# Will this change to a Trainium2 kernel pass its check?

The kernel runs 3 model parts in a row (siglip, confl, internlm) on the 8 cores of one Trainium2 chip. It is written with Tile and Bass and kept as a source tree under src/, which a build step joins into one file. The check builds it, runs it in the instruction-level simulator with the race detector on, and compares the outputs with a reference. The source before the change passes.

## The change

~~~diff
--- /dev/null
+++ b/src/common/order.py
@@ -0,0 +1,7 @@
+def sems(e, stage, *names):
+    return [e.tc.alloc_semaphore(f"{stage}_{n}") for n in names]
+def aps(*tensors):
+    return [t[:] for t in tensors]
+def banks(e, *numbers):
+    return [e.A.bank[b][:] for b in numbers]
+
--- a/src/siglip/norm_in.py
+++ b/src/siglip/norm_in.py
@@ -1,25 +1,56 @@
 from concourse import mybir
+from src.common.order import aps, banks, sems
 from src.siglip.config import EPS, K
 OP, AF = mybir.AluOpType, mybir.ActivationFunctionType
 def norm_in(e):
     nc, s, A = e.nc, e.sg, e.A
-    st = s.small[:, 0:18].rearrange("p (a b) -> p a b", a=3)
-    for t in range(4):
-        mv, rstd, nmr = s.small[:, 20 + 4 * t : 22 + 4 * t], s.small[:, 22 + 4 * t : 23 + 4 * t], s.small[:, 23 + 4 * t : 24 + 4 * t]
+    dv, po, ac, pe = sems(e, "sg_in", "dv", "po", "ac", "pe")
+    def stat(t):
+        st = s.small[:, 18 * (t % 2) : 18 * (t % 2) + 18].rearrange("p (a b) -> p a b", a=3)
         for j in range(3):
-            nc.vector.bn_stats(st[:, j, :], s.xin[:, t, j * 384 : (j + 1) * 384])
-        nc.vector.bn_aggr(mv, s.small[:, 0:18])
-        nc.vector.tensor_scalar(rstd, mv[:, 1:2], EPS, None, op0=OP.add)
-        nc.gpsimd.tensor_tensor(rstd, rstd, e.c.mhalf[:, 0:1], OP.pow)
-        nc.vector.scalar_tensor_tensor(nmr, mv[:, 0:1], -1.0, rstd, op0=OP.mult, op1=OP.mult)
-        nc.scalar.activation(s.xn[:, t, :], s.xin[:, t, :], AF.Identity, bias=nmr, scale=rstd)
-    for k in range(K):
-        ps = A.bf(k % 4, 4, 128)
+            op = nc.vector.bn_stats(st[:, j, :], s.xin[:, t, j * 384 : (j + 1) * 384])
+        op.then_inc(dv, 1)
+    def col(t, n):
+        return s.small[:, 40 + 4 * t + n : 41 + 4 * t + n]
+    done = {
+        (dv, 4 * 4 + 5): aps(s.xin, s.small, s.cols, s.hT),
+        (ac, 4 + 4): aps(s.xn, s.hT, s.xin, s.small, s.cols),
+        (po, 4): aps(e.c.mhalf, s.small),
+        (pe, 5): aps(s.xn, e.c.ident_b),
+    }
+    done[(dv, 4 * 4 + 5)] += banks(e, 0, 1, 2, 3, 4)
+    done[(ac, 4 + 4)] += banks(e, 0, 1, 2, 3, 4)
+    with e.tc.tile_critical(done=done):
+        stat(0)
         for t in range(4):
-            nc.tensor.transpose(ps[:, t, :], s.xn[:, t, k * 128 : (k + 1) * 128], e.c.ident_b[:])
-        src, g, b = ps.rearrange("p t f -> p (t f)"), s.cols[:, k : k + 1], s.cols[:, 9 + k : 10 + k]
-        if k % 2:
-            nc.scalar.activation(s.hT[:, k, :], src, AF.Identity, bias=b, scale=g)
-        else:
-            nc.vector.tensor_scalar(s.hT[:, k, :], src, g, b, op0=OP.mult, op1=OP.add)
+            mv = s.small[:, 40 + 4 * t : 42 + 4 * t]
+            nc.vector.wait_ge(dv, 4 * t + 1)
+            nc.vector.bn_aggr(mv, s.small[:, 18 * (t % 2) : 18 * (t % 2) + 18]).then_inc(dv, 1)
+            nc.vector.wait_ge(dv, 4 * t + 2)
+            nc.vector.tensor_scalar(col(t, 2), col(t, 1), EPS, None, op0=OP.add).then_inc(dv, 1)
+            nc.gpsimd.wait_ge(dv, 4 * t + 3)
+            nc.gpsimd.tensor_tensor(col(t, 3), col(t, 2), e.c.mhalf[:, 0:1], OP.pow).then_inc(po, 1)
+            if t < 3:
+                st = s.small[:, 18 * ((t + 1) % 2) : 18 * ((t + 1) % 2) + 18].rearrange("p (a b) -> p a b", a=3)
+                for j in range(3):
+                    nc.vector.bn_stats(st[:, j, :], s.xin[:, t + 1, j * 384 : (j + 1) * 384])
+            nc.vector.wait_ge(po, t + 1)
+            nc.vector.scalar_tensor_tensor(col(t, 2), col(t, 0), -1.0, col(t, 3), op0=OP.mult, op1=OP.mult).then_inc(dv, 2 if t < 3 else 1)
+            nc.scalar.wait_ge(dv, 4 * t + 4)
+            nc.scalar.activation(s.xn[:, t, :], s.xin[:, t, :], AF.Identity, bias=col(t, 2), scale=col(t, 3)).then_inc(ac, 1)
+            nc.tensor.wait_ge(ac, t + 1)
+            for k in range(K):
+                ps = A.bf(k // 2, 2, 4, 128)[:, k % 2, t, :]
+                op = nc.tensor.transpose(ps, s.xn[:, t, k * 128 : (k + 1) * 128], e.c.ident_b[:])
+                if t == 3 and (k % 2 or k == K - 1):
+                    op.then_inc(pe, 1)
+        for k in range(K):
+            src = A.bf(k // 2, 2, 512)[:, k % 2, :]
+            g, b = s.cols[:, k : k + 1], s.cols[:, 9 + k : 10 + k]
+            if k % 2:
+                nc.scalar.wait_ge(pe, k // 2 + 1)
+                nc.scalar.activation(s.hT[:, k, :], src, AF.Identity, bias=b, scale=g).then_inc(ac, 1)
+            else:
+                nc.vector.wait_ge(pe, k // 2 + 1)
+                nc.vector.tensor_scalar(s.hT[:, k, :], src, g, b, op0=OP.mult, op1=OP.add).then_inc(dv, 1)
 
~~~

## Review

The change puts norm_in into one tile_critical with four semaphores. Which files of src/ use norm_in, tile_critical, the small tile or the bank tiles?

~~~text
$ grep -rnE 'norm_in|tile_critical|\.small|\.bank|def bf|sg_in|alloc_semaphore' src
src/schedule.py:3:from src.siglip import attn as sg_attn, ffn as sg_ffn, load as sg_load, norm_in, proj as sg_proj, qkv as sg_qkv
src/schedule.py:9:    norm_in.norm_in(e)
src/internlm/attn.py:13:    new, mx, nm, total, d = (s.small[:, a : a + 2] for a in (8, 10, 12, 14, 16))
src/internlm/qkv.py:6:    ssq = s.small[0:64, 0:2]
src/internlm/qkv.py:35:    nc.vector.tensor_reduce(s.small[:, 8:10], s.t1[:, 0:2, :], axis=mybir.AxisListType.X, op=OP.add)
src/common/arena.py:22:        self.bank = [nc.alloc_psum_tensor(f"bank{i}", [128, 512], F32) for i in range(8)]
src/common/arena.py:31:        return view(self.bank[b][:], shape)
src/common/arena.py:32:    def bf(self, b, *shape):
src/common/arena.py:33:        return view(self.bank[b][:].bitcast(BF), shape)
src/confl/attn.py:9:    attn.scores(nc, e.c, e.A, q, k, SCALE, PAD, s.P, s.PT, s.small[:, 0:8], [0, 1, 2], [3, 4])
src/confl/attn.py:10:    den = s.small[:, 16:32].rearrange("p (s h) -> p s h", s=8)
src/siglip/norm_in.py:4:def norm_in(e):
src/siglip/norm_in.py:6:    st = s.small[:, 0:18].rearrange("p (a b) -> p a b", a=3)
src/siglip/norm_in.py:8:        mv, rstd, nmr = s.small[:, 20 + 4 * t : 22 + 4 * t], s.small[:, 22 + 4 * t : 23 + 4 * t], s.small[:, 23 + 4 * t : 24 + 4 * t]
src/siglip/norm_in.py:11:        nc.vector.bn_aggr(mv, s.small[:, 0:18])
src/siglip/attn.py:7:    attn.scores(e.nc, e.c, e.A, q, k, SCALE, 0, s.P, s.PT, s.small[:, 40:48], [0, 1, 2], [3, 4])
src/siglip/attn.py:8:    den = s.small[:, 64:80].rearrange("p (s h) -> p s h", s=8)
~~~

The first grep showed norm_in called at src/schedule.py line 9 and the bank tensors allocated at src/common/arena.py line 22. Which pages in docs describe the section, its done argument and allocated semaphores?

~~~text
$ grep -rnE 'tile_critical|done=|critical section|alloc_semaphore' docs
(library or docs, not printed)
~~~

The grep pointed to docs/trainium-docs/programming-models/02-tile.md lines 118 to 173 for sections. What does the body promise about waits within one engine, what must the done keys satisfy, and what happens to instructions before and after the section?

~~~text
$ cat -n docs/trainium-docs/programming-models/02-tile.md | sed -n '114,180p'
(library or docs, not printed)
~~~

Lines 118 to 173 of the page showed that Tile adds no order inside the body, even on one engine, waits for outside work per tensor, and needs the body to add exactly the largest listed value of each semaphore. Hazards opened: (a) unordered accesses of small, xn, the banks inside the body; (b) hT written while PE still reads an aliased xn; (c) wrong totals. Where does src/common/arena.py place the tiles and banks, and by which call?

~~~text
$ cat -n src/common/arena.py | sed -n '1,60p'
1	from concourse import mybir
2	BF, F32 = mybir.dt.bfloat16, mybir.dt.float32
3	SIZE = {BF: 2, F32: 4}
4	BASE = 16512
5	TOTAL = 212_800
6	CONST = 0
7	W_A = 6144
8	W_B = 55872
9	W_C = 72256
10	KT = 96832
11	MID = 129600
12	ACT = 160320
13	def nbytes(shape, dtype):
14	    n = SIZE[dtype]
15	    for d in shape[1:]:
16	        n *= d
17	    return n
18	class Arena:
19	    def __init__(self, nc):
20	        self.nc, self.placed = nc, {}
21	        self.slab = nc.alloc_sbuf_tensor("slab", [128, TOTAL + 32], mybir.dt.uint8)
22	        self.bank = [nc.alloc_psum_tensor(f"bank{i}", [128, 512], F32) for i in range(8)]
23	    def place(self, name, shape, dtype, offset):
24	        end = offset + nbytes(shape, dtype)
25	        assert offset % 32 == 0 and end <= TOTAL, (name, offset, end)
26	        self.placed[name] = (offset, end)
27	        return self.nc.alloc_sbuf_tensor_at(name, list(shape), dtype, offset=BASE + offset)
28	    def place_all(self, plan, prefix=""):
29	        return Placed({k: self.place(prefix + k, s, d, o) for k, (o, s, d) in plan.items()})
30	    def f32(self, b, *shape):
31	        return view(self.bank[b][:], shape)
32	    def bf(self, b, *shape):
33	        return view(self.bank[b][:].bitcast(BF), shape)
34	class Placed:
35	    def __init__(self, tensors):
36	        self.__dict__.update(tensors)
37	def view(ap, shape):
38	    n = 1
39	    for d in shape:
40	        n *= d
41	    ap = ap[:, 0:n]
42	    if len(shape) == 1:
43	        return ap
44	    names = "abcd"[: len(shape)]
45	    return ap.rearrange(f"p ({' '.join(names)}) -> p {' '.join(names)}", **dict(zip(names, shape)))
~~~

The lines showed tiles placed by alloc_sbuf_tensor_at over a slab (src/common/arena.py lines 21, 27). At which offsets and shapes are xin, xn, hT, small and cols placed in the siglip plan, and where do mhalf and ident_b lie?

~~~text
$ grep -rnE '"(xin|xn|hT|small|cols)"|mhalf|ident_b' src
src/internlm/attn.py:31:        nc.tensor.transpose(pt[:, g, :], s.pb[:, g, :], e.c.ident_b[:])
src/internlm/plan.py:4:    "cols": (CONST + 5952, [128, 16], F32),
src/internlm/plan.py:12:    "xn": (ACT, [64, 2, 1024], BF),
src/internlm/plan.py:13:    "small": (ACT + 4096, [128, 128], F32),
src/internlm/plan.py:14:    "hT": (ACT + 4608, [128, 16, 128], BF),
src/internlm/cache.py:10:                nc.tensor.transpose(ps[:, b, :], ring[:, half * 8 + b, :], e.c.ident_b[:])
src/internlm/qkv.py:10:    nc.gpsimd.tensor_tensor(ssq, ssq, e.c.mhalf[0:64, 0:2], OP.pow)
src/internlm/qkv.py:17:            nc.tensor.transpose(ps[:, k, r, :], s.xn[:, r, k * 128 : (k + 1) * 128], e.c.ident_b[0:64, 0:64])
src/internlm/qkv.py:38:        nc.tensor.transpose(pt[:, g, :], s.qb[:, g, :], e.c.ident_b[:])
src/common/proj.py:9:            nc.tensor.transpose(ps[:, k, :], src[:, (k0 + k) * 128 : (k0 + k + 1) * 128], c.ident_b[0:W, 0:W])
src/common/proj.py:20:            nc.tensor.transpose(ps[:, k, :], src[:, k0 + k, :], c.ident_b[:])
src/common/norm.py:17:    nc.gpsimd.tensor_tensor(rs, rs, c.mhalf[:, 0:W], OP.pow)
src/common/attn.py:15:                nc.tensor.transpose(pt[:, kt, :], p[:, kt * 128 : (kt + 1) * 128], c.ident_b[:])
src/common/consts.py:5:    "ident_b": (CONST + 0, [128, 128], BF),
src/common/consts.py:11:    "mhalf": (CONST + 5632, [128, 80], F32),
src/common/consts.py:18:    nc.gpsimd.tensor_copy(c.ident_b[:], c.ident_f[:])
src/common/consts.py:20:    nc.gpsimd.memset(c.mhalf[:], -0.5)
src/common/consts.py:33:    nc.tensor.transpose(psum[:, 0:n], rows[0:n, :], c.ident_b[0:n, 0:n])
src/common/ffn.py:35:            nc.tensor.matmul(ps.rearrange("p n t -> p (n t)"), lhsT=c.ident_b[:], rhs=piece[:, r, :], start=r == 0, stop=r == 7)
src/confl/plan.py:9:    "cols": (CONST + 2432, [128, 128], F32),
src/confl/plan.py:44:    "small": (ACT + 19904, [128, 128], F32),
src/confl/conv.py:16:                pick = e.c.ident_b[0:16, m : m + 1].to_broadcast([16, WW])
src/confl/load.py:29:            nc.tensor.transpose(ps[:, t, :], s.rep[:, n, t, :], e.c.ident_b[:])
src/confl/load.py:35:            nc.gpsimd.tensor_scalar(s.diag[:, 15 * k + j, :], e.c.ident_b[:], s.taps[:, 8 * j + k : 8 * j + k + 1], None, op0=OP.mult)
src/confl/qkv.py:35:        nc.tensor.transpose(ps[:, t, :, :].rearrange("p h e -> p (h e)"), s.P[:, 0, t * 128 : (t + 1) * 128], e.c.ident_b[:])
src/siglip/norm_in.py:13:        nc.gpsimd.tensor_tensor(rstd, rstd, e.c.mhalf[:, 0:1], OP.pow)
src/siglip/norm_in.py:19:            nc.tensor.transpose(ps[:, t, :], s.xn[:, t, k * 128 : (k + 1) * 128], e.c.ident_b[:])
src/siglip/plan.py:5:    "cols": (CONST + 1824, [128, 72], F32),
src/siglip/plan.py:11:    "xin": (ACT, [128, 4, 1152], BF),
src/siglip/plan.py:12:    "xn": (ACT + 9216, [128, 4, 1152], BF),
src/siglip/plan.py:13:    "hT": (ACT + 18432, [128, K, 512], BF),
src/siglip/plan.py:18:    "small": (ACT + 43168, [128, 128], F32),
~~~

The lines showed xin, xn, hT, small at ACT plus 0, 9216, 18432, 43168. Where do the docs say what is judged by the race detector?

~~~text
$ grep -rnE '[Rr]ace detector|semaphore race|in order|same engine|write-after|pipelin.*(drain|complete)' docs
(library or docs, not printed)
~~~

The grep pointed to docs/trainium-docs/memories/02-psum.md lines 189 to 206 on conflicts per bank. In the change DVE reads bank k // 2 at even k and the scalar engine reads the same bank at odd k, each after a pe wait: hazard (d). Do two reads by two engines of one bank count as a conflict?

~~~text
$ cat -n docs/trainium-docs/memories/02-psum.md | sed -n '170,225p'
(library or docs, not printed)
~~~

Lines 187 to 206 of the page count simultaneous reads by two engines of one bank and quadrant as a collision, and say the detector reports unordered ones. Where do the libraries hold the code or text that decides PsumBankConflict?

~~~text
$ grep -rnE 'PsumBankConflict|PSUM_COLLISION|psum_bank_conflict|bank conflict' lib/concourse
(library or docs, not printed)
~~~

The grep pointed to lib/concourse/race_detector.pyi line 44. Does the stub there include read against read?

~~~text
$ cat -n lib/concourse/race_detector.pyi | sed -n '1,80p'
(library or docs, not printed)
~~~

The stub includes reads and ignores bytes, so hazard (d) stays live. Hazard (e) is a refusal, because listed tensors share bytes with the slab of src/common/arena.py line 21. Does any line of src/ access the slab or open a tile pool?

~~~text
$ grep -rnE 'slab|tile_pool|pool\(' src
src/common/arena.py:21:        self.slab = nc.alloc_sbuf_tensor("slab", [128, TOTAL + 32], mybir.dt.uint8)
~~~

src accesses the slab on no line besides its allocation. What value does K have in src/siglip/config.py, which sets how many banks hold an even and an odd k?

~~~text
$ grep -rnE 'K\b.*=' src/siglip/config.py
1:D, K, W = 1152, 9, 64
~~~

K is 9, so banks 0 to 3 each hold an even and an odd k. Totals: dv 1 + 3 times 4 + 3 + 5 = 21, ac 4 + 4 = 8, po 4, pe 5. Does the check report the bank conflict of hazard (d)?

## Verdict

1. The change makes norm_in one tile_critical with done=. 02-tile.md lines 118 and 153: with done=, what ran earlier on a tensor is still waited for by the instructions of the body that access that tensor, but Tile adds no wait between the body's own instructions. Before, Tile serialised accesses per PSUM bank (02-psum.md line 206).
2. Totals match the keys: dv 1 + 3 × 4 + 3 + 5 = 21, ac 4 + 4 = 8, po 4, pe 5. Each semaphore is incremented by one engine, so a semaphore race is likely out.
3. Tiles: xin, xn, hT and small start at ACT + 0, 9216, 18432 and 43168 (siglip/plan.py lines 11 to 18), so hT does not cover xn. In small, statistics use columns 0 to 35 and the rest 40 to 55; waits on dv and po order their reuse.
4. Refusal over the slab (arena.py line 21): src/ never accesses it, so likely none, though the deciding library code was not seen.
5. Heaviest risk: banks 0 to 3 now hold two k each. The old code put one k at a time into bank k % 4, so each bank was read by one engine in that loop. Now bank 0 is read by DVE for k = 0 and by the scalar engine for k = 1. The wait right before each is pe >= 1; neither waits for the other. With K = 9, the same holds for banks 1 to 3.
6. 02-psum.md lines 187 to 206 and race_detector.pyi lines 44 to 49 count two reads by different engines of one bank and quadrant, with nothing ordering them, as PsumBankConflict, whatever the bytes. It is a RaceCondition, so the check likely stops on bank 0.

Forecast: data race.

## The check

~~~text
tile_stack_siglip_confl_internlm.py: 34 modules, 927 lines
E   concourse.bass_interp.WorkerRaceCondition: Worker process crashed during simulation: 1 (exit code 1), 2 (exit code 1), 3 (exit code 1), 4 (exit code 1), 5 (exit code 1), 6 (exit code 1), 7 (exit code 1), 8 (exit code 1)
E   Worker 1 raised bass_rust.PsumBankConflict: PSUM bank conflict (core 0): Activation READ(bank0) and the earlier DVE READ(bank0) both use PSUM bank 0, partitions 0-31, and nothing orders them: the earlier instruction is DVE instruction #30 and engine Activation is only synchronized with DVE instructions through #29. Two engines may not access one 2048-byte PSUM bank within the same 32-partition quadrant at the same time, reads included and whether or not their bytes overlap (here partitions 0-127 on DVE and 0-127 on Activation): the bank is one single-ported RAM per partition and the hardware does not arbitrate. On trn2 the NEFF runs to completion and NRT reports TRAINIUM_NC_ERROR_TYPE_PSUM_COLLISION (NRT_EXEC_COMPLETED_WITH_ERR, code 1004), a colliding read can return corrupted data and a colliding Activation or DVE write is mostly dropped; measured for every pairing of a PE write, an Activation read or write and a DVE read or write in one block, clean across quadrants and across banks. Order the two with a semaphore wait, or put them on different banks. (neuron-cc's scheduler fe
E   Prior Instruction I-362 : DVE TensorScalarPtr wait:S[DVE_88]>=5 out=[dt.bfloat16@timed_kernel/sg_hT_110_set:[[4608, 128], [1, 512]]] in=[dt.bfloat16@bank0_set:[[1024, 128], [1, 512]], dt.float32@timed_kernel/sg_cols_102_set:[[72, 128], [1, 1]], dt.float32@timed_kernel/sg_cols_102_set+9:[[72, 128], [1, 1]]] op0=AluOpType.mult reverse0=False op1=AluOpType.add reverse1=False apply_transpose=False is_tensor_scalar_addr=False is_scalar_tensor_tensor=False is_tensor_tensor_scan=False negate_second_output=False  update:S[sg_in_dv]++1 layer=timed_kernel
E   Current Instruction I-364 : ACT Activation wait:S[DVE_88]>=5 out=[dt.bfloat16@timed_kernel/sg_hT_110_set+512:[[4608, 128], [1, 512]]] in=[dt.bfloat16@bank0_set+512:[[1024, 128], [1, 512]], dt.float32@timed_kernel/sg_cols_102_set+10:[[72, 128], [1, 1]], dt.float32@timed_kernel/sg_cols_102_set+1:[[72, 128], [1, 1]], 0] func=ActivationFunctionType.Identity  update:S[sg_in_ac]++1 layer=timed_kernel
E   Prior READ AP: PhysicalAccessPattern(ap=[[1024, 128], [1, 512]], offset=0, dtype=dt.bfloat16, dynamic_ap_info=None, memref='bank0', memsetref='bank0_set', shape_register=None, bass_ap=None)
E   Current READ AP: PhysicalAccessPattern(ap=[[1024, 128], [1, 512]], offset=512, dtype=dt.bfloat16, dynamic_ap_info=None, memref='bank0', memsetref='bank0_set', shape_register=None, bass_ap=None)
E   Prior Instruction Traceback:
E     File "test_sim_stack_siglip_confl_internlm.py", line 1161, in test_tile_stack_siglip_confl_internlm
E       _rtest()
E     File "test_sim_stack_siglip_confl_internlm.py", line 867, in test_tile_stack_siglip_confl_internlm
E       _ret = tile_stack_siglip_confl_internlm_kernel(tc, ins, outs)
E     File "src/main.py:28, in tile_stack_siglip_confl_internlm_kernel
E       schedule__run(e)
E     File "src/schedule.py:9, in schedule__run
E       siglip_norm_in__norm_in(e)
E     File "src/siglip/norm_in.py:55, in siglip_norm_in__norm_in
E       nc.vector.tensor_scalar(s.hT[:, k, :], src, g, b, op0=siglip_norm_in__OP.mult, op1=siglip_norm_in__OP.add).then_inc(dv, 1)
E   Current Instruction Traceback:
E     File "test_sim_stack_siglip_confl_internlm.py", line 1161, in test_tile_stack_siglip_confl_internlm
E       _rtest()
E     File "test_sim_stack_siglip_confl_internlm.py", line 867, in test_tile_stack_siglip_confl_internlm
E       _ret = tile_stack_siglip_confl_internlm_kernel(tc, ins, outs)
E     File "src/main.py:28, in tile_stack_siglip_confl_internlm_kernel
E       schedule__run(e)
E     File "src/schedule.py:9, in schedule__run
E       siglip_norm_in__norm_in(e)
E     File "src/siglip/norm_in.py:52, in siglip_norm_in__norm_in
E       nc.scalar.activation(s.hT[:, k, :], src, siglip_norm_in__AF.Identity, bias=b, scale=g).then_inc(ac, 1)
E   (The other workers' errors are in this exception's `raised`, and on stderr.)
1 failed
~~~

## Finding the cause

The run confirmed hazard (d): PsumBankConflict on bank 0 between DVE at norm_in.py line 55 and the scalar engine at line 52. Does the check pass when each bank is read by one engine, with the totals kept at dv 16 + 5 = 21 and ac 4 + 4 = 8?

The message is PsumBankConflict: the Activation read of bank 0 and the earlier DVE read of bank 0 are unordered. The change places k = 2b and k = 2b + 1 together in bank b (A.bf(k // 2, ...)), but `if k % 2:` in src/siglip/norm_in.py still alternates engines by k. So line 55 (DVE, k = 0) and line 52 (scalar engine, k = 1) both follow a wait for pe >= 1 and neither waits for the other, though the bank is single-ported in each partition. Banks 1 to 3 have the same pattern. The old code put k into bank k % 4, so even k (DVE) used banks 0 and 2 and odd k (scalar engine) banks 1 and 3, and Tile ordered accesses; inside tile_critical Tile adds no waits between the body's instructions. Choosing the engine by bank gives banks 0, 2, 4 (k = 0, 1, 4, 5, 8) to DVE and banks 1, 3 (k = 2, 3, 6, 7) to the scalar engine.

~~~diff
--- a/src/siglip/norm_in.py
+++ b/src/siglip/norm_in.py
@@ -47,7 +47,7 @@
         for k in range(K):
             src = A.bf(k // 2, 2, 512)[:, k % 2, :]
             g, b = s.cols[:, k : k + 1], s.cols[:, 9 + k : 10 + k]
-            if k % 2:
+            if k // 2 % 2:
                 nc.scalar.wait_ge(pe, k // 2 + 1)
                 nc.scalar.activation(s.hT[:, k, :], src, AF.Identity, bias=b, scale=g).then_inc(ac, 1)
             else:
~~~

The check likely passes. DVE makes five increments of dv and the scalar engine four of ac in the last loop, so the listed totals of 21 and 8 stay exact. No bank is then read by two engines inside the section.

~~~text
tile_stack_siglip_confl_internlm.py: 34 modules, 927 lines
Relative error of output 0 in the simulator: 3.580e-03
Relative error of output 1 in the simulator: 4.733e-03
Relative error of output 2 in the simulator: 6.135e-03
1 passed
~~~

## Why

In src/siglip/norm_in.py the change puts k = 2b and k = 2b + 1 into bank b, for b = 0 to 3, but still picks the reading engine by `k % 2`. DVE at line 55 and the scalar engine at line 52 then read bank 0 after the same wait on pe, with nothing ordering the two. The run stopped with PsumBankConflict on those reads, whose columns differ. The patch changed just the condition, to `k // 2 % 2`, so one engine reads each bank in that loop; the totals of 21 and 8 stay exact, and the check passed.

To carry away: in these runs the hT copies failed when two engines read one bank with no order between them, and held, before the change and after the patch, where one engine read each bank in that loop.

Read before the verdict: docs/trainium-docs/programming-models/02-tile.md:114-180, src/common/arena.py:1-60, docs/trainium-docs/memories/02-psum.md:170-225, lib/concourse/race_detector.pyi:1-80.
